# Will this change to a Trainium2 kernel pass its check?

The kernel runs 3 model parts in a row (gemma, jetmoe, whisper) on the 8 cores of one Trainium2 chip. It is written with Tile and Bass and kept as a source tree under src/, which a build step joins into one file. The check builds it, runs it in the instruction-level simulator with the race detector on, and compares the outputs with a reference. The source before the change passes.

## The change

~~~diff
--- a/src/common/ring.py
+++ b/src/common/ring.py
@@ -4,6 +4,7 @@
     ring: "Ring"
     first: int
     sources: list
+    window: int = None
     def listed(self):
         return self.ring.holding(self.first, self.first + len(self.sources))
     def load(self, sync):
@@ -11,6 +12,8 @@
         for i, (src, shape) in enumerate(self.sources, self.first):
             if i >= ring.count:
                 sync.wait_ge(ring.freed, i - ring.count + 1)
+            if self.window and i >= self.window:
+                ring.take(sync, i - self.window)
             size = 1
             for extent in shape:
                 size *= extent
@@ -25,8 +28,8 @@
         self.freed = sems.one("freed")
     def holding(self, first, end):
         return [self.slots[i % self.count] for i in range(first, min(end, first + self.count))]
-    def feed(self, first, sources):
-        return Feed(self, first, sources)
+    def feed(self, first, sources, window=None):
+        return Feed(self, first, sources, window)
     def take(self, engine, i):
         engine.wait_ge(self.fed[i % self.count], 16 * (i // self.count + 1))
         return self.slots[i % self.count]
--- a/src/gemma/order_mlp.py
+++ b/src/gemma/order_mlp.py
@@ -46,28 +46,24 @@
     run(s3)
     run(u3)
     send_hidden(k, 0, 3, 3)
-def other_units(k):
-    load_down(k, "w0", 21)
-    n = 4
-    for g in (1, 2):
-        for t in range(NT):
-            if n >= len(k.hid_mine):
-                k.ex_hid.release(k.hid_mine[n % len(k.hid_mine)])
-            gate_up_pipeline(k, g, t, n)
-            send_hidden(k, g, t, n)
-            n += 1
-            if n == 8:
-                load_down(k, "w1_down", 7, "w1")
-def mlp_half(k):
-    first_units(k)
-    other_units(k)
+def other_units(k, g):
+    if g == 1:
+        load_down(k, "w0", 21)
+    for t in range(NT):
+        n = NT * g + t
+        if n >= len(k.hid_mine):
+            k.ex_hid.release(k.hid_mine[n % len(k.hid_mine)])
+        gate_up_pipeline(k, g, t, n)
+        send_hidden(k, g, t, n)
+    if g == 1:
+        load_down(k, "w1_down", 7, "w1")
 def down_tile(k, t, between=None):
     steps = down(k, t)
-    if t > 1:
-        output_columns(k, t - 2)
     run(steps, 1)
     if t:
         share(k, t - 1, "z")
+    if t > 1:
+        output_columns(k, t - 2)
     if between:
         between()
     run(steps)
--- a/src/jetmoe/config.py
+++ b/src/jetmoe/config.py
@@ -27,8 +27,7 @@
 N_PIECES = ND * F // PIECE
 BLOCKS_PER_PIECE = PIECE // P
 RING = 11
-EARLY_SLOTS = 5
-EARLY = 4
+EARLY = 9
 LATE = 5
 UP_START = 10
 BLOCKS_BEFORE = 11
--- a/src/jetmoe/loads.py
+++ b/src/jetmoe/loads.py
@@ -5,17 +5,17 @@
 def load_gates(k):
     loads = [whole(k.gates, by_tile(k.ins["gates"])), whole(k.gT16, by_partition(k.ins["g_m"]))]
     k.stream.section("jetmoe_gates", loads)
-def load_shared(k, after):
+def load_shared(k):
     slices = [(k.ws[:, n], by_partition(k.ins[name])) for n, name in enumerate(("w_sg", "w_su"))]
     loads = [Load([k.ws], slices), whole(k.wsd, by_partition(k.ins["w_sd"]))]
-    k.stream.section("jetmoe_shared", loads, after=after, window=(0, 2))
+    k.stream.section("jetmoe_shared", loads, window=(0, 2))
 def load_own_gates(k):
     first = k.index.on(k.nc.scalar) * QOWN
     k.stream.aside(
         k.nc.scalar, [(k.gates_own[b::TB, :], k.ins["gates"][bass.ds(first + P * b, QOWN), :]) for b in range(TB)]
     )
-def load_ring(k, first, end, after=None):
-    k.stream.section(f"ring{first}", [k.ring.feed(first, k.pieces[first:end])], after=after)
+def load_ring(k, first, end, after=None, window=None):
+    k.stream.section(f"ring{first}", [k.ring.feed(first, k.pieces[first:end], window)], after=after)
 def keep_own_rows(k):
     for _, rank in k.net.topology.arms(POOL):
         for b in range(TB):
--- a/src/jetmoe/order.py
+++ b/src/jetmoe/order.py
@@ -21,9 +21,9 @@
 from src.jetmoe.routed import Pipeline, gate_section, up_section, up_start_section
 from src.jetmoe.shared import shared_activate, shared_gather, shared_products, shared_rows_exchange, shared_turn
 FETCHING = (PE, DVE, ACT, POOL)
-def first_part(k, after):
+def first_part(k):
     place_early(k)
-    load_shared(k, after)
+    load_shared(k)
     load_own_gates(k)
     k.nc.scalar.preload_act_table(AF.Silu)
     make_tables(k)
--- a/src/schedule.py
+++ b/src/schedule.py
@@ -4,9 +4,9 @@
 from src.gemma.order_attention import attention_half
 from src.gemma.down import output_columns, store as store_gemma
 from src.gemma.plan import place_output
-from src.gemma.order_mlp import down_tile, end as end_gemma, last_share, mlp_half
+from src.gemma.order_mlp import down_tile, end as end_gemma, first_units, last_share, other_units
 from src.jetmoe.combine import store
-from src.jetmoe.config import BATCHES, D as D_JETMOE, EARLY, EARLY_SLOTS, LATE, OWN, RING, TB, batch_columns
+from src.jetmoe.config import BATCHES, D as D_JETMOE, EARLY, LATE, OWN, RING, TB, batch_columns
 from src.jetmoe.loads import load_gates, load_ring, weight_pieces
 from src.jetmoe.order import (
     begin_start, early_tile, end, fall_back, finish_batch, first_part, fourth_part, last_tile, load_counts, projections,
@@ -19,33 +19,42 @@
     before_x, cross_half, first_norm, first_residual, mlp_half as whisper_mlp, queries, self_attention,
 )
 from src.whisper.plan import open_exchange, place_first, place_late, place_middle, place_small, place_x
+def early_pieces(j, end):
+    first = len(j.ring.slots)
+    add_slots(j, end)
+    load_ring(j, first, end, window=2)
 def gemma(g, j):
     attention_half(g)
     place_gates(j)
     load_gates(j)
-    mlp_half(g)
+    first_units(g)
+    other_units(g, 1)
+    j.pieces = weight_pieces(j.ins)
+    place_ring(j)
+    early_pieces(j, 2)
+    other_units(g, 2)
 def gemma_to_jetmoe(g, j):
     place_output(g)
     j.x = in_place(g.out_all, D_JETMOE)
-    j.pieces = weight_pieces(j.ins)
-    place_ring(j)
+    early_pieces(j, 3)
     down_tile(g, 0)
-    first_part(j, g.last_product)
-    add_slots(j, EARLY_SLOTS)
-    load_ring(j, 0, EARLY)
+    first_part(j)
+    early_pieces(j, 5)
     down_tile(g, 1)
+    early_pieces(j, 7)
     second_part(j)
     down_tile(g, 2)
+    early_pieces(j, EARLY)
     third_part(j)
     down_tile(g, 3, lambda: fourth_part(j))
     last_share(g)
     begin_start(j)
     output_columns(g, 2)
     early_tile(j, 0)
-    early_tile(j, 1)
     output_columns(g, 3)
     load_counts(j)
-    early_tile(j, 2)
+    for b in (1, 2):
+        early_tile(j, b)
     end_gemma(g)
 def jetmoe(g, j, w):
     last_tile(j, NT - 1)
~~~

## Review

The diff adds a window wait inside Feed.load and moves ring slots and ring loads earlier. This look opens the ring file to ask how load, take, holding and the semaphores fed and freed are written before the change.

~~~text
$ cat -n src/common/ring.py | sed -n '1,60p'
1	from dataclasses import dataclass
2	@dataclass
3	class Feed:
4	    ring: "Ring"
5	    first: int
6	    sources: list
7	    def listed(self):
8	        return self.ring.holding(self.first, self.first + len(self.sources))
9	    def load(self, sync):
10	        ring = self.ring
11	        for i, (src, shape) in enumerate(self.sources, self.first):
12	            if i >= ring.count:
13	                sync.wait_ge(ring.freed, i - ring.count + 1)
14	            size = 1
15	            for extent in shape:
16	                size *= extent
17	            dst = ring.slots[i % ring.count][:, 0:size]
18	            if len(shape) == 2:
19	                dst = dst.rearrange("p (a d) -> p a d", a=shape[0])
20	            sync.dma_start(out=dst, in_=src).then_inc(ring.fed[i % ring.count], 16)
21	class Ring:
22	    def __init__(self, sems, count):
23	        self.count, self.slots = count, []
24	        self.fed = sems.many("fed", count)
25	        self.freed = sems.one("freed")
26	    def holding(self, first, end):
27	        return [self.slots[i % self.count] for i in range(first, min(end, first + self.count))]
28	    def feed(self, first, sources):
29	        return Feed(self, first, sources)
30	    def take(self, engine, i):
31	        engine.wait_ge(self.fed[i % self.count], 16 * (i // self.count + 1))
32	        return self.slots[i % self.count]
33	class Signals:
34	    def __init__(self):
35	        self.owed = []
36	    def __call__(self, instruction, *sems):
37	        queue = [*self.owed, *sems]
38	        if queue:
39	            instruction.then_inc(queue[0], 1)
40	        self.owed = queue[1:]
41	class Blocks:
42	    def __init__(self, ring, engine, first, count, per_piece):
43	        self.ring, self.engine, self.first, self.per_piece = ring, engine, first, per_piece
44	        self.left, self.pieces = [per_piece] * count, []
45	    def at(self, n, width):
46	        i, at = divmod(n, self.per_piece)
47	        while len(self.pieces) <= i:
48	            self.pieces.append(self.ring.take(self.engine, self.first + len(self.pieces)))
49	        return self.pieces[i][:, at * width : (at + 1) * width]
50	    def used(self, n):
51	        i = n // self.per_piece
52	        self.left[i] -= 1
53	        return [] if self.left[i] else [self.ring.freed]
~~~

The lines showed each piece adds 16 to the fed semaphore of its slot, fed[i % ring.count], and load waits on freed from piece ring.count on. The window wait uses take on the sync engine for piece i minus window. What does schedule.py set as the order around add_slots, load_ring and place_ring?

~~~text
$ cat -n src/schedule.py | sed -n '1,80p'
1	from src.common.handover import in_place, to_everyone
2	from src.common.order import Warm
3	from src.gemma.config import NT
4	from src.gemma.order_attention import attention_half
5	from src.gemma.down import output_columns, store as store_gemma
6	from src.gemma.plan import place_output
7	from src.gemma.order_mlp import down_tile, end as end_gemma, last_share, mlp_half
8	from src.jetmoe.combine import store
9	from src.jetmoe.config import BATCHES, D as D_JETMOE, EARLY, EARLY_SLOTS, LATE, OWN, RING, TB, batch_columns
10	from src.jetmoe.loads import load_gates, load_ring, weight_pieces
11	from src.jetmoe.order import (
12	    begin_start, early_tile, end, fall_back, finish_batch, first_part, fourth_part, last_tile, load_counts, projections,
13	    rows, second_part, shared_tiles, start_rows, third_part,
14	)
15	from src.jetmoe.plan import add_slots, place_gates, place_ring
16	from src.whisper.config import D as D_WHISPER
17	from src.whisper.loads import load_first
18	from src.whisper.order import (
19	    before_x, cross_half, first_norm, first_residual, mlp_half as whisper_mlp, queries, self_attention,
20	)
21	from src.whisper.plan import open_exchange, place_first, place_late, place_middle, place_small, place_x
22	def gemma(g, j):
23	    attention_half(g)
24	    place_gates(j)
25	    load_gates(j)
26	    mlp_half(g)
27	def gemma_to_jetmoe(g, j):
28	    place_output(g)
29	    j.x = in_place(g.out_all, D_JETMOE)
30	    j.pieces = weight_pieces(j.ins)
31	    place_ring(j)
32	    down_tile(g, 0)
33	    first_part(j, g.last_product)
34	    add_slots(j, EARLY_SLOTS)
35	    load_ring(j, 0, EARLY)
36	    down_tile(g, 1)
37	    second_part(j)
38	    down_tile(g, 2)
39	    third_part(j)
40	    down_tile(g, 3, lambda: fourth_part(j))
41	    last_share(g)
42	    begin_start(j)
43	    output_columns(g, 2)
44	    early_tile(j, 0)
45	    early_tile(j, 1)
46	    output_columns(g, 3)
47	    load_counts(j)
48	    early_tile(j, 2)
49	    end_gemma(g)
50	def jetmoe(g, j, w):
51	    last_tile(j, NT - 1)
52	    add_slots(j, RING)
53	    load_ring(j, EARLY, RING, j.squares[-1])
54	    for t in range(NT):
55	        store_gemma(g, t)
56	    shared_tiles(j)
57	    g.map.free("rows")
58	    fall_back(j)
59	    j.map.free("keep", "temp")
60	    load_ring(j, RING, -LATE)
61	    place_x(w)
62	    projections(j, w.x_landing)
63	def jetmoe_to_whisper(j, w):
64	    def hand_on(k, i):
65	        cols = batch_columns(i)
66	        n = min(cols.stop, D_WHISPER) - cols.start
67	        if n > 0:
68	            to_everyone(k.ex, w.x_landing, slice(cols.start, cols.start + n), k.near[i][0:OWN:TB, 0, 0:n])
69	    place_first(w)
70	    load_first(w)
71	    start_rows(j)
72	    load_ring(j, len(j.pieces) - LATE, None)
73	    rows(j)
74	    place_middle(w)
75	    w.warm = Warm(w, j.warm.zeros)
76	    before_x(w)
77	    for i in range(len(BATCHES)):
78	        finish_batch(j, i, hand_on)
79	    end(j)
80	def whisper(j, w):
~~~

The diff to schedule.py has nine early pieces now loading between the Gemma units and tiles. This look asks what src/gemma/plan.py places, and what it frees.

~~~text
$ cat -n src/gemma/plan.py | sed -n '1,80p'
1	from src.common.arena import Space
2	from src.common.types import F32, N_CORES, P
3	from src.gemma.config import COLS, D, FC, HD, KD, NG, NT, T
4	def place_loads(k):
5	    m: Space = k.map
6	    k.ga_raw = m.tile("work", "ga_raw", [P, KD])
7	    k.rot_raw = m.tile("w1", "rot_raw", [P, 2, NT, P])
8	    k.x = [m.tile("hid0", f"x{t}", [P, D]) for t in range(NT)]
9	    k.wq = m.tile("hid2", "wq", [P, KD, HD])
10	    k.wk = m.tile("hid2", "wk", [P, KD, P])
11	    k.wv = m.tile("hid2", "wv", [P, KD, P])
12	    k.wo = m.tile("wo", "wo", [P, 16, COLS])
13	    k.xs = m.tile("work", "xs", [P, NT, COLS])
14	    k.g2_raw = m.tile("w1", "g2_raw", [1, 2, COLS])
15	    k.gm_raw = m.tile("work", "gm_raw", [P, 2])
16	    k.gr_raw = m.tile("work", "gr_raw", [16, 2])
17	    k.w_all, k.w_rest, k.w_down = {}, {}, []
18	    for name in ("w_gate", "w_up"):
19	        k.w_rest[name] = m.tile("wr", f"{name}_rest", [P, 2, FC])
20	        k.w_all[name, 0] = m.tile("w0", f"{name}0", [P, 16, 384])
21	def place_attention(k):
22	    m = k.map
23	    k.xT = [m.tile("hid1", f"xT{u}", [P, KD, 256]) for u in range(2)]
24	    k.mixT = [m.tile("hid3", f"mixT{t}", [P, N_CORES, 2, P]) for t in range(NT)]
25	    k.cs = m.tile("w1", "cs", [P, 3, T])
26	    k.rot = m.tile("w1", "rot", [P, 2, NT, P])
27	    k.k_mine = [m.tile("w2", f"k_mine{u}", [P, 256]) for u in range(2)]
28	    k.v_mine = [m.tile("w2", f"v_mine{u}", [P, 2, P]) for u in range(2)]
29	    k.k_raw = [m.tile("w1", f"k_raw{u}", [P, 2, 256]) for u in range(2)]
30	    k.kT = [m.tile("w1", f"kT{u}", [P, 2, 256]) for u in range(2)]
31	    k.v = [m.tile("w1", f"v{u}", [P, 2, 2, P]) for u in range(2)]
32	    k.tmp_k = [m.tile("w1", f"tmp_k{i}", [P, 2, 256]) for i in range(2)]
33	    k.tmp_q = [m.tile("w1", f"tmp_q{i}", [P, 2, P]) for i in range(2)]
34	    k.q_raw = [m.tile("w1", f"q_raw{i}", [P, 2, P]) for i in range(2)]
35	    k.qT = [m.tile("w2", f"qT{t}", [P, 2, P]) for t in range(NT)]
36	    k.mix = [m.tile("w2", f"mix{t}", [P, 2, P]) for t in range(NT)]
37	    k.att = [
38	        m.tiles("w2", [(f"th{i}", [P, 384], F32), (f"p{i}", [P, 384]), (f"pT{i}", [P, 384])])
39	        | m.tiles("work", [(f"st{i}", [P, 8], F32)])
40	        for i in range(2)
41	    ]
42	    k.yg = [m.tile("w2", f"yg{t}", [P, COLS], F32) for t in range(NT)]
43	    k.junk = m.tile("keep", "junk", [P, COLS])
44	    k.junk_x = m.tile("w2", "junk_x", [P, D])
45	    k.sx, k.sx_eps, k.ra = (m.tile("work", name, [P, NT], F32) for name in ("sx", "sx_eps", "ra"))
46	def place_mlp(k):
47	    m = k.map
48	    k.h_main = [m.tile("h2", f"h_main{t}", [P, 16, P]) for t in range(NT)]
49	    k.h_rest = [m.tile("h2", f"h_rest{t}", [P, 2, P]) for t in range(NT)]
50	    k.row = {n: m.tile("work", f"row_{n}", [P, P], F32) for n in "yx"}
51	    k.rows = {n: m.tile("work", f"rows_{n}", [P, P], F32) for n in "yx"}
52	    k.mine = [m.tile("keep", f"mine{t}", [P, 8], F32) for t in range(NT)]
53	    k.r = [m.tile("keep", f"roots{t}", [P, 8], F32) for t in range(NT)]
54	    k.x1 = m.tile("keep", "x1_mine", [P, NT, COLS])
55	    k.x1T = [(m.tile("work", f"x1T{t}", [P, 2, P]), m.tile("work", f"x1r{t}", [16, 2, P])) for t in range(NT)]
56	    k.r2 = m.tile("work", "r2", [P, NT, P], F32)
57	    k.diag = m.tile("work", "diag", [P, P], F32)
58	    k.gate = m.tile("work", "gate", [P, 3, P], F32)
59	    k.gelu = [m.tile("work", f"gelu{i}", [P, 3, P]) for i in range(2)]
60	    k.up = [m.tile("work", f"up{i}", [P, 3, P]) for i in range(2)]
61	    k.hid_mine = [m.tile("work", f"hid_mine{i}", [P, 3, P]) for i in range(5)]
62	def open_early(k):
63	    landing = [*k.k_raw, *k.v, *k.mixT, *k.rows.values(), *k.h_main, *k.h_rest]
64	    k.ex = k.net.open(landing, sends=24, lanes=6)
65	def place_hidden(k, tiles):
66	    for t in tiles:
67	        k.map.free(f"hid{t}")
68	        k.hid.update({(t, g): k.map.tile(f"hid{t}", f"hid{t}{g}", [P, N_CORES, 3, P]) for g in range(NG)})
69	def place_output(k):
70	    m = k.map
71	    m.free("h2", "w2", "wr")
72	    k.y2 = [m.tile("mine", f"y2_{i}", [P, COLS], F32) for i in range(2)]
73	    k.row["z"], k.rows["z"] = (m.tile("mine", name, [P, P], F32) for name in ("row_z", "rows_z"))
74	    k.out_all = [m.tile("rows", f"out{t}", [P, N_CORES, COLS]) for t in range(NT)]
75	    k.ex_out = k.net.open([k.rows["z"], *k.out_all], sends=8, lanes=8)
~~~

This look asks for the whole order of the units and of down_tile in src/gemma/order_mlp.py.

~~~text
$ cat -n src/gemma/order_mlp.py | sed -n '1,80p'
1	from src.common.order import run
2	from src.gemma.config import NT
3	from src.gemma.down import down, output_columns
4	from src.gemma.loads import load_down, load_gate_up
5	from src.gemma.mlp import gate_up, gate_up_pipeline, send_hidden
6	from src.gemma.oproj import mlp_input, mlp_scale, residual, share
7	from src.gemma.plan import place_hidden
8	def first_units(k):
9	    k.hid = {}
10	    place_hidden(k, range(3))
11	    s0, s1, s2, s3 = (mlp_scale(k, t) for t in range(NT))
12	    u0, u1, u2, u3 = (gate_up(k, 0, t, t) for t in range(NT))
13	    run(u0, 1)
14	    share(k, 2, "x")
15	    mlp_input(k, 2)
16	    run(u0, 1)
17	    residual(k, 3)
18	    run(u0, 1)
19	    run(s0, 1)
20	    share(k, 3, "x")
21	    mlp_input(k, 3)
22	    run(u1, 1)
23	    run(s0)
24	    run(u0)
25	    run(u1, 1)
26	    run(s1, 1)
27	    run(u1, 1)
28	    run(s1)
29	    run(u1)
30	    run(u2, 3)
31	    run(s2, 1)
32	    place_hidden(k, (3,))
33	    k.ex.settle()
34	    k.ex_hid = k.net.open(k.hid.values(), sends=12, lanes=5)
35	    load_gate_up(k, 2, None)
36	    load_down(k, "wo", 8)
37	    send_hidden(k, 0, 0, 0)
38	    send_hidden(k, 0, 1, 1)
39	    run(u3, 1)
40	    run(s2)
41	    run(u2)
42	    send_hidden(k, 0, 2, 2)
43	    run(u3, 1)
44	    run(s3, 1)
45	    run(u3, 1)
46	    run(s3)
47	    run(u3)
48	    send_hidden(k, 0, 3, 3)
49	def other_units(k):
50	    load_down(k, "w0", 21)
51	    n = 4
52	    for g in (1, 2):
53	        for t in range(NT):
54	            if n >= len(k.hid_mine):
55	                k.ex_hid.release(k.hid_mine[n % len(k.hid_mine)])
56	            gate_up_pipeline(k, g, t, n)
57	            send_hidden(k, g, t, n)
58	            n += 1
59	            if n == 8:
60	                load_down(k, "w1_down", 7, "w1")
61	def mlp_half(k):
62	    first_units(k)
63	    other_units(k)
64	def down_tile(k, t, between=None):
65	    steps = down(k, t)
66	    if t > 1:
67	        output_columns(k, t - 2)
68	    run(steps, 1)
69	    if t:
70	        share(k, t - 1, "z")
71	    if between:
72	        between()
73	    run(steps)
74	    if t == 0:
75	        k.ex_hid.settle()
76	        k.ex.settle()
77	        k.map.free("work")
78	    k.map.free(f"hid{t}")
79	def last_share(k):
80	    share(k, NT - 1, "z")
~~~

The lines placed two y2 tiles and one rows_z in src/gemma/plan.py lines 72 to 73. Hazards to settle: y2 or rows_z reused when output_columns(k, t - 2) moves behind share; slot regions over live tiles; the deadlock of queued loads; fed counts; w1_down order. What does src/gemma/down.py write and read?

~~~text
$ cat -n src/gemma/down.py | sed -n '1,70p'
1	from src.common.exchange import slots
2	from src.common.handover import store_on_root
3	from src.common.matmul import accumulate, scaled_sum
4	from src.common.norms import square_sum
5	from src.common.types import ACT, ALU, P
6	from src.gemma.config import COLS, NG, ROOT_D
7	from src.gemma.oproj import scale
8	ORDER = [(r, g, j) for some in (range(6), (6, 7)) for g in range(NG) for r in some for j in range(3)]
9	def down(k, t):
10	    nc, y = k.nc, k.map.bank("y2", [P, COLS], turn=t)
11	    pairs = [(k.hid[t, g][:, r, j, :], k.w_down[9 * r + 3 * g + j]) for r, g, j in ORDER]
12	    half = len(pairs) // 2
13	    accumulate(nc, y[:], pairs[:half], last=False)
14	    yield
15	    k.last_product = accumulate(nc, y[:], pairs[half:], first=False)
16	    square_sum(nc, y[:], k.mine[t][:, 2:3], k.junk[:], ROOT_D)
17	    nc.vector.tensor_tensor(out=k.y2[t % 2][:], in0=y[:], in1=k.g_m2[:], op=ALU.mult)
18	def output_columns(k, t):
19	    own = k.x1[:, t, :]
20	    scaled_sum(k.nc, own, k.y2[t % 2][:], scale(k, t, "z"), own)
21	    k.ex_out.everyone(k.out_all[t][:], own, **slots(1)).wait()
22	def store(k, t):
23	    rows = k.out[P * t : P * t + P, :]
24	    store_on_root(k, {ACT: [(rows, k.out_all[t][:].rearrange("p r c -> p (r c)"))]})
~~~

src/gemma/plan.py imports Space, the memory map, from src/common/arena.py. This look asks whether slots are put at fixed addresses.

~~~text
$ cat -n src/common/arena.py | sed -n '1,80p'
1	from src.common.plan import BANKS, BANK_BYTES, N_BANKS, PLAN, SBUF_BYTES
2	from src.common.types import BF16, F32, I32
3	_BYTES = {BF16: 2, F32: 4, I32: 4}
4	_ALIGN = 32
5	def bytes_of(shape, dtype):
6	    size = _BYTES[dtype]
7	    for n in shape[1:]:
8	        size *= n
9	    return -(-size // _ALIGN) * _ALIGN
10	class Arena:
11	    def __init__(self, sbuf, psum):
12	        self.sbuf, self.psum = sbuf, psum
13	        self.claims = {}
14	        self.names = set()
15	        self.bank_tiles = 0
16	    def claim(self, layer, region):
17	        key = layer, region
18	        if key not in self.claims:
19	            start, size = PLAN[layer][region]
20	            assert start % _ALIGN == 0 and start + size <= SBUF_BYTES, key
21	            for other, (lo, hi, _) in self.claims.items():
22	                assert start + size <= lo or hi <= start, f"{key} lies on {other}, which is not free"
23	            self.claims[key] = [start, start + size, 0]
24	        return self.claims[key]
25	    def tile(self, layer, region, name, shape, dtype):
26	        claim, size = self.claim(layer, region), bytes_of(shape, dtype)
27	        start, end, used = claim
28	        assert start + used + size <= end, f"{layer} {region}: no room for {name}, {used} + {size} of {end - start}"
29	        assert (layer, name) not in self.names, f"two tiles of {layer} are named {name}"
30	        self.names.add((layer, name))
31	        claim[2] += size
32	        return self.sbuf.tile(list(shape), dtype, name=f"{layer}_{name}", offset=start + used)
33	    def bank(self, layer, bank, shape, dtype, name):
34	        assert 0 <= bank and bank + -(-bytes_of(shape, dtype) // BANK_BYTES) <= N_BANKS
35	        self.bank_tiles += 1
36	        return self.psum.tile(list(shape), dtype, name=f"{layer}_{name}_{self.bank_tiles}", offset=bank * BANK_BYTES)
37	class Space:
38	    def __init__(self, arena, layer):
39	        self.arena, self.layer = arena, layer
40	    def tile(self, region, name, shape, dtype=BF16):
41	        return self.arena.tile(self.layer, region, name, shape, dtype)
42	    def tiles(self, region, specs):
43	        return {name: self.tile(region, name, *spec) for name, *spec in specs}
44	    def free(self, *regions):
45	        for region in regions:
46	            del self.arena.claims[self.layer, region]
47	    def banks(self, what):
48	        return BANKS[self.layer][what]
49	    def bank(self, what, shape, dtype=F32, turn=0):
50	        bank = BANKS[self.layer].get(what, what)
51	        bank = bank[turn % len(bank)] if isinstance(bank, tuple) else bank
52	        return self.arena.bank(self.layer, bank, shape, dtype, what)
~~~

down.py showed that the write of y2[t % 2] stands after the yield, so it still follows output_columns(k, t - 2). scale comes from src/gemma/oproj.py, as does share. Which tiles does share write and which does scale read?

~~~text
$ cat -n src/gemma/oproj.py | sed -n '1,80p'
1	from src.common.exchange import slots, stacked
2	from src.common.matmul import accumulate_in_steps, copy, evacuate_scaled, scaled_sum, turn
3	from src.common.norms import rsqrt_of_rows, share_as_row, square_sum
4	from src.common.spread import diagonal, sum_rows
5	from src.common.types import ALU, BF16, DVE, P
6	from src.gemma.config import COLS, EPS, ROOT_D
7	def share(k, t, n):
8	    i, block = "yxz".index(n), k.ex_out if n == "z" else k.ex
9	    row, landing = k.row[n][32 * t : 32 * t + 1, :], k.rows[n][32 * t : 32 * t + 8, :]
10	    k.last_row = share_as_row(k, block, "row_" + n, k.mine[t][:, i : i + 1], row, landing)
11	def output_projection(k, t):
12	    nc = k.nc
13	    y = k.map.bank("y", [P, COLS], turn=t)
14	    pairs = [(k.mixT[t][:, i // 2, i % 2, :], k.wo[:, i, :]) for i in range(16)]
15	    yield from accumulate_in_steps(nc, y[:], pairs, (7,))
16	    square_sum(nc, y[:], k.mine[t][:, 0:1], k.junk[:], ROOT_D)
17	    nc.vector.tensor_tensor(out=k.yg[t][:], in0=y[:], in1=k.g_a2[:], op=ALU.mult)
18	def scale(k, t, n):
19	    i, eight = 2 * "yxz".index(n), slice(32 * t, 32 * t + 8)
20	    return rsqrt_of_rows(k, "sum_" + n, k.rows[n][eight, :], k.const.ones32[eight, 0:1], EPS, k.r[t][:, i : i + 2])
21	def residual(k, t):
22	    r = scale(k, t, "y")
23	    scaled_sum(k.nc, k.x1[:, t, :], k.yg[t][:], r, k.xs[:, t, :])
24	    square_sum(k.nc, k.x1[:, t, :], k.mine[t][:, 1:2], k.junk[:], ROOT_D)
25	def mlp_input(k, t):
26	    nc, x1 = k.nc, k.x1[:, t, :]
27	    main, rest = (x1[:, cols].rearrange("p (m j) -> p j m", j=2) for cols in (slice(0, 256), slice(256, 288)))
28	    ps = k.map.bank("x1T", [P, 4, P], BF16)
29	    turn(nc, k.const.ident, [(ps[:, j, :], main[:, j, :]) for j in range(2)])
30	    turn(nc, k.const.ident, [(ps[0:16, 2 + j, :], rest[:, j, :]) for j in range(2)])
31	    a, b = k.x1T[t]
32	    evacuate_scaled(nc, DVE, [(a[:, j, :], ps[:, j, :], j) for j in range(2)], k.gm)
33	    landing = k.h_main[t][:].rearrange("p (R j) q -> p R j q", j=2)
34	    k.ex.everyone(landing, a[:], **slots(2)).wait()
35	    k.last_x1T = evacuate_scaled(nc, DVE, [(b[:, j, :], ps[0:16, 2 + j, :], j) for j in range(2)], k.gr)
36	    k.ex.everyone(k.h_rest[t][:], b[:], **stacked(2)).wait()
37	def mlp_scale(k, t):
38	    diagonal(k, k.diag[:], scale(k, t, "x"))
39	    yield
40	    ps = k.map.bank("r2", [P, P])
41	    sum_rows(k, ps[:], k.diag[:])
42	    copy(k.nc, DVE, k.r2[:, t, :], ps[:])
~~~

arena.py lines 17 to 24 showed that a claim raises an assertion if it overlaps a claimed region, whether or not its readers have run. Which offsets does PLAN in src/common/plan.py give the slots and the Gemma regions?

~~~text
$ cat -n src/common/plan.py | sed -n '1,80p'
1	SBUF_BYTES = 212_832
2	BANK_BYTES = 2048
3	N_BANKS = 8
4	def _stack(base, sizes):
5	    spans = {}
6	    for name, size in sizes.items():
7	        spans[name] = (base, size)
8	        base += size
9	    return spans
10	def _end(spans, name):
11	    return sum(spans[name])
12	_GEMMA = _stack(
13	    0,
14	    {
15	        "hid0": 18432,
16	        "hid1": 18432,
17	        "hid2": 18432,
18	        "hid3": 18432,
19	        "wo": 9216,
20	        "h2": 18432,
21	        "wr": 9216,
22	        "w0": 24576,
23	        "w1": 24576,
24	        "w2": 24576,
25	        "work": 22400,
26	        "keep": 4288,
27	        "gates": 256,
28	    },
29	)
30	_ALL = {"const": (_end(_GEMMA, "gates"), 1568)}
31	_GEMMA["w1_down"] = (_GEMMA["w1"][0], 8064)
32	_GEMMA["rows"] = (_GEMMA["w2"][0], 18432)
33	_GEMMA["mine"] = (_end(_GEMMA, "rows"), 4736)
34	def _slots(*places):
35	    spans = [(_GEMMA[name][0] + offset + 8192 * i, 8192) for name, offset, count in places for i in range(count)]
36	    return {f"slot{i}": span for i, span in enumerate(spans)}
37	_JETMOE = {
38	    **_slots(("w1", 8064, 2), ("wr", 0, 1), ("hid0", 0, 2), ("hid1", 0, 2), ("hid2", 0, 2), ("hid3", 0, 2)),
39	    "shared": (_GEMMA["work"][0], 16896),
40	    "early": (_GEMMA["work"][0] + 16896, 5504),
41	    "gates": _GEMMA["gates"],
42	    "route": (_GEMMA["h2"][0], 4512),
43	    "zeros": (_GEMMA["wr"][0] + 8192, 1024),
44	    "hs_all": (_GEMMA["hid3"][0] + 16384, 11264),
45	    "arrive": (_GEMMA["h2"][0], 8192),
46	    "near": (_GEMMA["h2"][0] + 8192, 10240),
47	    "xT": (_GEMMA["w0"][0], 16384),
48	    "routed": (_GEMMA["w0"][0], 16384),
49	    "rows": (_GEMMA["w0"][0] + 16384, 16256),
50	    "sg": (_GEMMA["rows"][0], 14784),
51	    "temp": (_GEMMA["mine"][0], 3584),
52	    "keep": _GEMMA["keep"],
53	    "send": (_GEMMA["work"][0], 8192),
54	    "dense_a": (_GEMMA["hid3"][0] + 16384, 11264),
55	    "dense_b": (_GEMMA["rows"][0], 11264),
56	    "dense_w": (_GEMMA["h2"][0], 18432),
57	}
58	def _on(name, offset, size):
59	    return (_JETMOE[name][0] + offset, size)
60	_WHISPER = {
61	    "x": (_end(_JETMOE, "temp"), 2560),
62	    "load1": _on("sg", 0, 18432),
63	    "load2": _on("hs_all", 0, 11264),
64	    "load3": _on("shared", 8192, 8704),
65	    "keep": _on("keep", 0, 4288),
66	    "temp": _on("temp", 0, 3584),
67	    "w_mid": _on("slot5", 0, 18432),
68	    "w_up": _on("slot7", 0, 18432),
69	    "w_down": _on("slot3", 0, 18432),
70	    "memT": _on("slot9", 0, 16384),
71	    "kv": _on("routed", 0, 16384),
72	    "land": _on("slot0", 0, 16384),
73	    "small": _on("slot2", 0, 8192),
74	    "residual": _on("early", 0, 5504),
75	    "late1": _on("rows", 0, 12288),
76	    "residual2": _on("rows", 12288, 3968),
77	    "late2": _on("arrive", 0, 8192),
78	}
79	PLAN = {"all": _ALL, "gemma": _GEMMA, "jetmoe": _JETMOE, "whisper": _WHISPER}
80	BANKS = {
~~~

This look asks for the definition of the class behind k.stream in src/common.

~~~text
$ grep -rnE 'def |class ' src/common
src/common/handover.py:3:def in_place(tiles, width):
src/common/handover.py:5:def to_everyone(block, landing, cols, rows):
src/common/handover.py:7:def store_on_root(k, by_engine):
src/common/registers.py:2:def load_values(k, src, engines, low, high, reason):
src/common/registers.py:7:class CoreIndex:
src/common/registers.py:8:    def __init__(self, nc):
src/common/registers.py:10:    def on(self, queue):
src/common/registers.py:14:def by_core(k, engine, queue, values):
src/common/arena.py:5:def bytes_of(shape, dtype):
src/common/arena.py:10:class Arena:
src/common/arena.py:11:    def __init__(self, sbuf, psum):
src/common/arena.py:16:    def claim(self, layer, region):
src/common/arena.py:25:    def tile(self, layer, region, name, shape, dtype):
src/common/arena.py:33:    def bank(self, layer, bank, shape, dtype, name):
src/common/arena.py:37:class Space:
src/common/arena.py:38:    def __init__(self, arena, layer):
src/common/arena.py:40:    def tile(self, region, name, shape, dtype=BF16):
src/common/arena.py:42:    def tiles(self, region, specs):
src/common/arena.py:44:    def free(self, *regions):
src/common/arena.py:47:    def banks(self, what):
src/common/arena.py:49:    def bank(self, what, shape, dtype=F32, turn=0):
src/common/spread.py:3:def spread_row(k, out, row):
src/common/spread.py:5:def gather_columns(k, out, rows):
src/common/spread.py:8:def split(nc, hi, lo, value):
src/common/spread.py:11:def diagonal(k, out, column):
src/common/spread.py:13:def sum_rows(k, out, values):
src/common/spread.py:15:def feature_columns(k, rows, cols, ps):
src/common/spread.py:20:class SplitSpread:
src/common/spread.py:21:    def __init__(self, k, diag, out, bank):
src/common/spread.py:24:    def hi(self, c, col, engine=DVE):
src/common/spread.py:26:    def lo(self, c, col):
src/common/spread.py:31:    def multiply(self, c):
src/common/spread.py:35:    def out(self, c):
src/common/stream.py:7:class Load:
src/common/stream.py:10:def by_partition(ap):
src/common/stream.py:13:def by_tile(ap):
src/common/stream.py:16:def as_row(ap):
src/common/stream.py:18:def in_steps(tile, src, step):
src/common/stream.py:20:def whole(tile, src):
src/common/stream.py:22:class Stream:
(152 lines in all)
~~~

common/plan.py put slot0 and slot1 inside w1 behind w1_down, slot2 in wr, slots 3 to 8 in hid0 to hid2, so each early_pieces comes after the free of its region as far as read. share writes row_z and rows_z at offset 32 * t, scale reads the eight rows of its own t. How does Stream issue a section and what does after do?

~~~text
$ cat -n src/common/stream.py | sed -n '1,80p'
1	from dataclasses import dataclass
2	from src.common.order import start_after
3	from src.common.steps import critical
4	from src.common.types import P
5	N_SEMS = 24
6	@dataclass
7	class Load:
8	    tiles: list
9	    pieces: list
10	def by_partition(ap):
11	    rest = " ".join("abc"[: len(ap.shape) - 1])
12	    return ap.rearrange(f"(p k) {rest} -> p k {rest}", p=P)
13	def by_tile(ap):
14	    rest = " ".join("abc"[: len(ap.shape) - 1])
15	    return ap.rearrange(f"(t p) {rest} -> p t {rest}", p=P)
16	def as_row(ap):
17	    return ap.rearrange("(o n) -> o n", o=1)
18	def in_steps(tile, src, step):
19	    return Load([tile], [(tile[:, i : i + step], src[:, i : i + step]) for i in range(0, tile.shape[1], step)])
20	def whole(tile, src):
21	    return Load([tile], [(tile[:], src)])
22	class Stream:
23	    def __init__(self, tc, sems):
24	        self.tc, self.nc, self.sems = tc, tc.nc, sems
25	        self.turns = sems.many("load", N_SEMS)
26	        self.began = sems.one("stream_began")
27	        self.turn = 0
28	    def _listed(self, load, counts, done):
29	        for dst, src in load.pieces:
30	            sem = self.turns[self.turn % N_SEMS]
31	            self.turn += 1
32	            counts[sem] = counts.get(sem, 0) + 16
33	            done.setdefault((sem, counts[sem]), []).extend(load.tiles)
34	            yield sem, counts[sem], dst, src
35	    def section(self, name, loads, after=None, window=None):
36	        counts, done, queue = {}, {}, []
37	        for load in loads:
38	            if isinstance(load, Load):
39	                queue.extend(self._listed(load, counts, done))
40	            else:
41	                done.setdefault((self.began, 1), []).extend(load.listed())
42	                queue.append(load)
43	        sync, landed = self.nc.sync, []
44	        with critical(self, name, done) as section:
45	            if after is not None:
46	                start_after(self.tc, section, after)
47	            if (self.began, 1) in done:
48	                sync.nop().then_inc(self.began, 1)
49	            for item in queue:
50	                if not isinstance(item, tuple):
51	                    item.load(sync)
52	                    continue
53	                sem, value, dst, src = item
54	                if window and len(landed) >= max(window):
55	                    sync.wait_ge(*landed[-window[1]])
56	                if len(landed) >= N_SEMS:
57	                    sync.wait_ge(*landed[-N_SEMS])
58	                sync.dma_start(out=dst, in_=src).then_inc(sem, 16)
59	                landed.append((sem, value))
60	    def behind(self, pieces, earlier):
61	        for n, (dst, src) in enumerate(pieces):
62	            load = self.nc.sync.dma_start(out=dst, in_=src)
63	            if n == 0:
64	                start_after(self.tc, load.ins, earlier)
65	    def aside(self, engine, pieces):
66	        for dst, src in pieces:
67	            engine.dma_start(out=dst, in_=src)
~~~

stream.py showed that a ring section marks its slots done at stream_began 1 after a nop, with fed counts kept by hand. order_mlp.py imports load_down from src/gemma/loads.py. This look asks what load_down frees and tiles, and which weights sit in w1 and w2.

~~~text
$ cat -n src/gemma/loads.py | sed -n '1,60p'
1	import concourse.bass as bass
2	from src.common.stream import Load, as_row, by_partition, by_tile, in_steps, whole
3	from src.common.types import N_CORES, P
4	from src.gemma.config import COLS
5	def load_columns(k):
6	    mine = bass.ds(k.index.on(k.nc.scalar) * COLS, COLS)
7	    k.stream.aside(k.nc.scalar, [(k.xs[:], by_tile(k.ins["x"])[:, :, mine])])
8	def rest(k, which):
9	    w, pieces = k.w_rest[which], []
10	    for r in range(N_CORES):
11	        rows = k.ins[which][COLS * r + 256 : COLS * (r + 1), :].rearrange("(i j) c -> i j c", j=2)
12	        pieces.append((w[16 * r : 16 * r + 16, :, :], rows))
13	    return Load([w], pieces)
14	def load_attention(k):
15	    ins = k.ins
16	    def by_row(tile, name):
17	        return in_steps(tile, by_partition(ins[name]), 6)
18	    def x(t):
19	        return whole(k.x[t], ins["x"][P * t : P * t + P, :])
20	    ga = whole(k.ga_raw, by_partition(ins["g_a"]))
21	    tables = [(k.rot_raw[:, i], by_tile(ins[name])) for i, name in enumerate(("cos", "sin"))]
22	    small = [(k.g2_raw[:, i], as_row(ins[name])) for i, name in enumerate(("g_a2", "g_m2"))]
23	    small.append((k.gm_raw[:], by_partition(ins["g_m"][0:256])))
24	    small.append((k.gr_raw[:], ins["g_m"][256:288].rearrange("(i j) -> i j", j=2)))
25	    wk, wv, wq = by_row(k.wk, "w_k"), by_row(k.wv, "w_v"), by_row(k.wq, "w_q")
26	    wo = in_steps(k.wo, by_tile(ins["w_o"]), 2)
27	    loads = [ga, x(0), x(1), wk, Load([k.rot_raw], tables), wv, x(2), x(3)]
28	    loads += [Load([k.g2_raw, k.gm_raw, k.gr_raw], small), wq, wo, rest(k, "w_gate"), rest(k, "w_up")]
29	    k.stream.section("gemma_first", loads)
30	def main_rows(k, name, g, step):
31	    w = k.w_all[name, g]
32	    dst = w[:].rearrange("p (R j) c -> p R j c", j=2)
33	    src = k.ins[name].rearrange("(R q) c -> R q c", q=COLS)[:, 0:256, 384 * g : 384 * (g + 1)]
34	    src = src.rearrange("R (p j) c -> p R j c", j=2)
35	    cuts = [(slice(r, r + step), j) for r in range(0, N_CORES, step) for j in range(2)]
36	    return Load([w], [(dst[:, rs, j, :], src[:, rs, j, :]) for rs, j in cuts])
37	def load_first_group(k, name, after):
38	    k.stream.section(f"gemma_{name}", [main_rows(k, name, 0, 2)], after=after)
39	def load_gate_up(k, g, after):
40	    k.map.free(f"w{g}")
41	    for name in ("w_gate", "w_up"):
42	        k.w_all[name, g] = k.map.tile(f"w{g}", f"{name}{g}", [P, 16, 384])
43	    k.stream.section(f"gemma_gate_up{g}", [main_rows(k, name, g, 8) for name in ("w_gate", "w_up")], after=after)
44	def load_down(k, region, count, old=None):
45	    k.map.free(old or region)
46	    rows = k.ins["w_down"].rearrange("(n i p) c -> n p i c", p=P, i=2)
47	    loads = []
48	    for _ in range(count):
49	        n = len(k.w_down) // 2
50	        w = k.map.tile(region, f"w_down{n}", [P, 2, COLS])
51	        k.w_down += [w[:, 0, :], w[:, 1, :]]
52	        loads.append(whole(w, rows[n]))
53	    k.stream.section(f"gemma_down{len(k.w_down)}", loads)
~~~

Slots 0 and 1 now enter w1 straight after group 1, over w_gate1 and w_up1. Does the section in src/gemma/mlp.py list those weights and w_rest in its done map?

~~~text
$ grep -rnE . src/gemma/mlp.py
1:from src.common.exchange import slots
2:from src.common.matmul import accumulate
3:from src.common.steps import critical, gated
4:from src.common.types import AF, P
5:from src.gemma.config import KD
6:NAMES = ("w_gate", "w_up")
7:def hidden_pairs(k, name, g, t, j):
8:    f = P * (3 * g + j)
9:    w = k.w_all[name, g][:, :, P * j : P * j + P]
10:    main = [(w[:, kk, :], k.h_main[t][:, kk, :]) for kk in range(16)]
11:    return main + [(k.w_rest[name][:, kk - 16, f : f + P], k.h_rest[t][:, kk - 16, :]) for kk in range(16, KD)]
12:def spread_scale(k, t):
13:    return k.r2[:, t : t + 1, :].to_broadcast([P, 3, P])
14:def gate_up(k, g, t, n):
15:    nc, i = k.nc, n % 2
16:    ps = {name: k.map.bank(name, [P, 3, P], turn=n) for name in NAMES}
17:    for j in range(3):
18:        for name in NAMES:
19:            accumulate(nc, ps[name][:, j, :], hidden_pairs(k, name, g, t, j))
20:        yield
21:    r2, h = spread_scale(k, t), k.hid_mine[n % len(k.hid_mine)]
22:    scratch = k.gate[:], k.gelu[i][:], k.up[i][:]
23:    gated(nc, AF.Gelu_apprx_tanh, h[:], ps["w_gate"][:], ps["w_up"][:], r2, scratch)
24:def gate_up_pipeline(k, g, t, n):
25:    nc, i, (pe, dve, act) = k.nc, n % 2, k.sems.steps()
26:    ps = {name: k.map.bank(name + "_section", [P, 3, P], turn=n) for name in NAMES}
27:    gelu, up, h = k.gelu[i], k.up[i], k.hid_mine[n % len(k.hid_mine)]
28:    read = [*(k.w_all[name, g] for name in NAMES), *k.w_rest.values(), k.h_main[t], k.h_rest[t]]
29:    done = {
30:        (pe, 2): read,
31:        (dve, 1): [ps["w_gate"]],
32:        (dve, 2): [ps["w_up"], k.r2],
33:        (act, 1): [k.gate],
34:        (dve, 3): [gelu, up, h],
35:    }
36:    r2 = spread_scale(k, t)
37:    with critical(k, f"gate_up{n}", done):
38:        for name in NAMES:
39:            for j in range(3):
40:                last = accumulate(nc, ps[name][:, j, :], hidden_pairs(k, name, g, t, j))
(46 lines in all)
~~~

The lines answered yes: line 28 of src/gemma/mlp.py lists both w_all tiles and both w_rest tiles, under (pe, 2) in line 30. No byte or count conflict was found in the lines read. Settling of sends and the scheduler's own order were not read. Does the check agree?

## Verdict

1. The change feeds ring pieces 0 to 8 during Gemma, paced by fed; drops after from load_shared; moves output_columns(k, t - 2) behind share.
2. Bytes: slots 0 and 1 span 143232 to 159616, behind w1_down (135168 + 8064) and inside w1 (end 159744). Slot 2 follows the free of wr; slots 3 to 8 follow the frees of hid0, hid1 and hid2. arena.py line 22 is satisfied.
3. Early overwrite of group 1 weights or w_rest: mlp.py lines 28 and 30 list them. Closed.
4. Counts: piece i adds 16 to its own fed. The window waits for 16 from an earlier piece; piece 11 and later first wait for freed. Sections share stream_began. Closed, except that the scheduler's placement of the sections was not read.
5. y2[t % 2] is written after the yield, so after output_columns(t - 2). rows_z is split at 32 * t. Closed.
6. load_shared still follows both settles and the free of work. The settle code was not read, so this is open but weighs little.
7. Heaviest risk: SP blocked on fed or on a hid region. The waits point to earlier traced work, so likely no cycle. Outcome: passes.

Forecast: passes.

## The check

~~~text
tile_stack_gemma_jetmoe_whisper_b.py: 50 modules, 3221 lines
Relative error of output 0 in the simulator: 7.878e-03
Relative error of output 1 in the simulator: 8.921e-03
Relative error of output 2 in the simulator: 1.002e-02
1 passed
~~~

## What the pass rests on

The check passed with relative errors near 0.008 to 0.010. The choice taken is the place of output_columns(k, t - 2) in down_tile, moved by the change, before the second half of the steps of tile t. Does moving it just behind that half fail, and with which message?

There are two y2 tiles, and line 17 of src/gemma/down.py writes y2[t % 2] in the second half of down(k, t). output_columns(k, t - 2) reads the same tile, so it must be traced before run(steps). The change moved it later but kept it on the right side. Traced behind run(steps), the read for tiles 0 and 1 should follow the write of tiles 2 and 3. No race is expected, but output 0 should hold wrong values.

~~~diff
--- a/src/gemma/order_mlp.py
+++ b/src/gemma/order_mlp.py
@@ -62,11 +62,11 @@
     run(steps, 1)
     if t:
         share(k, t - 1, "z")
-    if t > 1:
-        output_columns(k, t - 2)
     if between:
         between()
     run(steps)
+    if t > 1:
+        output_columns(k, t - 2)
     if t == 0:
         k.ex_hid.settle()
         k.ex.settle()
~~~

The build and the run likely finish without a race or deadlock message, and the comparison fails with wrong values, output 0 far above 0.01, since tiles 0 and 1 take the y2 values of tiles 2 and 3.

~~~text
tile_stack_gemma_jetmoe_whisper_b.py: 50 modules, 3221 lines
Relative error of output 0 in the simulator: 5.786e-01
Relative error of output 1 in the simulator: 6.072e-01
Relative error of output 2 in the simulator: 8.881e-01
E   AssertionError: relative error 5.786214e-01 > 2e-2 in output 0
E   assert 0.5786213538454459 < 0.02
1 failed
~~~

## Why

In src/gemma/down.py, down(k, t) writes y2[t % 2] after its yield, and output_columns(k, t - 2) reads that same tile. In down_tile of src/gemma/order_mlp.py the change moves this read behind run(steps, 1) and the share, but leaves it ahead of run(steps), which holds the write. With the read traced behind run(steps), the kernel built and ran, but output 0 had a relative error of 5.786e-01 against a limit of 2e-2; the changed kernel had 7.878e-03. The runs do not isolate other parts of the change, such as the early ring slots, the window wait on fed, or the dropped after in load_shared. Here the outputs matched with each y2 tile read before its next write was traced, and failed with tiles 0 and 1 read after it.

Read before the verdict: src/common/ring.py:1-60, src/schedule.py:1-80, src/gemma/plan.py:1-80, src/gemma/order_mlp.py:1-80, src/gemma/down.py:1-70, src/common/arena.py:1-80, src/gemma/oproj.py:1-80, src/common/plan.py:1-80, src/common/stream.py:1-80, src/gemma/loads.py:1-60.
